# Will this change to a Trainium2 kernel pass its check?

The kernel runs 3 model parts in a row (beit, qwen317, starcoder3) on the 8 cores of one Trainium2 chip. It is written with Tile and Bass and kept as a source tree under src/, which a build step joins into one file. The check builds it, runs it in the instruction-level simulator with the race detector on, and compares the outputs with a reference. The source before the change passes.

## The change

~~~diff
--- a/src/common/exchange.py
+++ b/src/common/exchange.py
@@ -15,13 +15,14 @@
         assert engines.bit_count() == ENGINES[rank], (arm, rank)
         for out, src in sends:
             k.nc.gpsimd.remote_dma(out(rank), src, k.sem[landed], k.sem["first_sent"], pid=first % CORES, routing_id=arm.pa.rid, dma_engine_mask=engines)
-def first_waits(k, engine, landed, count, sent=0):
+def first_waits(k, engine, landed, sent=0):
     for arm in engine.switch_core_id(n=128):
         rank = arm.logical % CORES
         if sent:
             engine.wait_ge(k.sem["first_sent"], sent * ENGINES[rank])
         if rank == 0:
-            engine.wait_ge(k.sem[landed], count * FIRST)
+            for name, count in landed.items():
+                engine.wait_ge(k.sem[name], count * FIRST)
         elif not sent:
             engine.nop()
 
--- a/src/main.py
+++ b/src/main.py
@@ -31,6 +31,11 @@
 LOCAL = [*stream.names(), *counts.SEMS, *consts.SEMS, *b_load.SEMS, *b_fold.SEMS, *b_ln1.SEMS, *b_attn.SEMS, *b_oproj.SEMS, *b_mlp.SEMS, *b_tail.SEMS,
          *q_load.SEMS, *q_qkv.SEMS, *q_attn.SEMS, *q_oproj.SEMS, *mlp.SEMS, *s_norm.SEMS, *s_mlp.SEMS]
 REMOTE = [*b_attn.REMOTE, *b_oproj.REMOTE, *b_mlp.REMOTE, *b_tail.REMOTE, *q_oproj.REMOTE, *mlp.REMOTE, *s_norm.REMOTE, *s_mlp.REMOTE]
+def store(k, n):
+    for a in range(2):
+        out = k.outs[n][a * 128 : (a + 1) * 128, :].rearrange("(r q) (j c) -> j q r c", q=16, j=8)
+        for j in range(8):
+            k.nc.sync.dma_start(out=out[j], in_=k.sb(f"y{n}_sb")[16 * j : 16 * j + 16, a, :, :])
 def tile_stack_beit_qwen317_starcoder3_kernel(tc, ins, outs):
     nc = tc.nc
     base = -(-nc.sbuf_base // 32) * 32
@@ -42,8 +47,6 @@
             plan.place(part)
         k = Kit(tc, ins, outs, plan)
         k.y0_all = nc.dram_tensor("y0_all", [640, 1024], BF)
-        k.y1_all = nc.dram_tensor("y1_all", [256, 2048], BF)
-        k.y2_all = nc.dram_tensor("y2_all", [256, 3072], BF)
         k.sem = sems.take(tc, LOCAL, REMOTE)
         used = [n for n in plan.tensors if n not in (*second.FIRST_USED, *third.FIRST_USED)]
         end1, end2, end3 = (k.sem[f"end{n}"] for n in (1, 2, 3))
@@ -54,20 +57,21 @@
             first.act(k)
             first.dve(k)
             first.pool(k)
-        with tc.tile_critical(name="hidden", done={(end2, 1): k.memory(second.USED), (end2, 2): [k.y0_all[:, :], k.y1_all[:, :]]}):
+        with tc.tile_critical(name="hidden", done={(end2, 1): k.memory(n for n in second.USED if n != "y1_sb"), (end2, 2): [k.y0_all[:, :], k.sb("y1_sb")[:]]}):
             second.sp(k)
             second.pe(k)
             second.act(k)
             second.dve(k)
             second.pool(k)
-        nc.sync.dma_start(out=outs[1][:, :], in_=k.y1_all[:, :])
         with tc.If(rank == 0):
-            nc.sync.dma_start(out=outs[0][:, :], in_=k.y0_all[:, :])
-        with tc.tile_critical(name="last", done={(end3, 1): [*k.memory(third.USED), k.y2_all[:, :]]}):
+            nc.sync.dma_start(out=outs[0][:, :], in_=k.y0_all[:, :], max_dma_last_dim=1024)
+            store(k, 1)
+        with tc.tile_critical(name="last", done={(end3, 1): k.memory(third.USED)}):
             third.sp(k)
             third.pe(k)
             third.act(k)
             third.dve(k)
             third.pool(k)
-        nc.sync.dma_start(out=outs[2][:, :], in_=k.y2_all[:, :])
+        with tc.If(rank == 0):
+            store(k, 2)
 
--- a/src/qwen/plan.py
+++ b/src/qwen/plan.py
@@ -17,7 +17,7 @@
     wide, _ = stack(ACTS, ("q_h_all", (128, 2, 8, 256), BF), ("q_h2_all", (128, 2, 8, 256), BF))
     turned = stack(ACTS + 8_192, ("q_hT0", (128, 16, 128), BF))[0] + stack(ACTS + 30_720, ("q_hT1", (128, 16, 128), BF))[0]
     part, _ = stack(ACTS + 30_720, ("q_part", (128, 2, 2048), BF))
-    acts, end = stack(ACTS + 40_960, ("q_x1T", (128, 2, 256), F32), ("q_h2T", (128, 2, 256), BF), ("q_y1T", (128, 2, 256), BF), ("q_y1", (128, 2, 256), BF),
+    acts, end = stack(ACTS + 40_960, ("q_x1T", (128, 2, 256), F32), ("q_h2T", (128, 2, 256), BF), ("q_y1T", (128, 2, 384), BF), ("q_y1", (128, 2, 256), BF),
                       *mlp.ROWS, ("r_sq", (128, 2, 256), F32), ("r_g", (128, 2, 384), F32), ("r_tok", (128, 2, 64), F32), ("r_rs", (128, 2, 16), F32),
                       ("s_mom", (128, 2, 48), F32), ("s_h", (128, 2, 384), BF))
     assert end <= ACTS + 58_880, end - ACTS
--- a/src/sections/second.py
+++ b/src/sections/second.py
@@ -7,7 +7,7 @@
 from src.star import mlp as s_mlp
 from src.star import norm as s_norm
 Q, S = q_mlp.M, s_mlp.M
-FIRST_USED = ("q_recv", "q_y1T", "q_y1", "m_hid", "m_silu", "s_mom", "s_t", "s_h", "s_h_all", "s_wup", "s_wdown", "s_bd", "s_res", "s_part", "s_recv")
+FIRST_USED = ("q_recv", "q_y1T", "q_y1", "m_hid", "m_silu", "s_mom", "s_t", "s_h", "s_h_all", "s_wup", "s_wdown", "s_bd", "s_res", "s_part", "s_recv", "s_xa", "s_xb", "s_xr", "y1_sb")
 USED = (*FIRST_USED, "b_y0", "ident", "pick", "ones32", "twos32", "eps5", "eps6", "warm", "vecs2", "q_h2_all", "q_wgu", "q_wdown", "q_part", "q_x1T",
         "r_sq", "r_g", "r_tok", "r_rs")
 def pe(k):
@@ -59,11 +59,13 @@
     q_mlp.up_dve(k, 4)
     s_norm.moments_dve(k, 0)
     s_norm.norm_dve(k, 0)
+    s_norm.order_dve(k, 0)
     q_mlp.up_dve(k, 5)
     mlp.down_dve(k, Q, 1)
     s_norm.out_dve(k, 1)
     s_norm.moments_dve(k, 1)
     s_norm.norm_dve(k, 1)
+    s_norm.order_dve(k, 1)
     mlp.down_dve(k, S, 0)
 def pool(k):
     b_tail.rows_pool(k)
@@ -82,8 +84,6 @@
     for name, count in (("m_ed", 7), ("m_ea", 7), ("f_p", 6)):
         sp.wait_ge(k.sem[name], count)
     sp.nop().then_inc(k.sem["end2"], 1)
-    exchange.first_waits(k, sp, "y0_in", 5)
-    for name, count in (("y1_in", 64),):
-        sp.wait_ge(k.sem[name], count)
+    exchange.first_waits(k, sp, {"y0_in": 5, "y1_in": 2})
     sp.nop().then_inc(k.sem["end2"], 1)
 
--- a/src/sections/third.py
+++ b/src/sections/third.py
@@ -1,9 +1,9 @@
 from src.common import exchange, mlp
 from src.star import mlp as s_mlp
 S = s_mlp.M
-FIRST_USED = ("s_y2",)
-USED = ("spread", "vecs2", "m_hid", "s_h_all", "s_wup", "s_wdown", "s_part", "s_recv", "s_res", "s_y2")
-SENDS = {"a_sent": 5, "h_sent": 4, "d_sent": 5, "y_sent": 4, "p_sent": 6, "sent": 14}
+FIRST_USED = ("s_y2", "y2_sb")
+USED = ("spread", "vecs2", "m_hid", "s_h_all", "s_wup", "s_wdown", "s_part", "s_recv", "s_res", *FIRST_USED)
+SENDS = {"a_sent": 5, "h_sent": 4, "d_sent": 5, "y_sent": 4, "p_sent": 6, "sent": 4}
 def pe(k):
     s_mlp.up_pe(k, 3)
     s_mlp.up_pe(k, 4)
@@ -25,10 +25,8 @@
     s_mlp.rows_pool(k, 1)
 def sp(k):
     sp = k.nc.sync
-    for a in range(2):
-        sp.wait_ge(k.sem[f"y2_in{a}"], 48)
     for name, n in SENDS.items():
         sp.wait_ge(k.sem[name], n * exchange.SENT)
-    exchange.first_waits(k, sp, "y0_in", 5, sent=5)
+    exchange.first_waits(k, sp, {"y2_in": 2}, sent=9)
     sp.nop().then_inc(k.sem["end3"], 1)
 
--- a/src/star/load.py
+++ b/src/star/load.py
@@ -3,7 +3,7 @@
 from src.qwen.load import END as QWEN_END
 WUP = QWEN_END
 BDOWN = WUP + CHUNKS
-WDOWN = BDOWN + 3
+WDOWN = BDOWN + 1
 END = WDOWN + 2 * CHUNKS
 def loads(k):
     out = []
@@ -11,9 +11,8 @@
     for c in range(CHUNKS):
         at = slice(c * CHUNK, (c + 1) * CHUNK)
         out.append((k.sb("s_wup")[:, :, at], up[:, :, at], free))
-    bias = k.ins["starcoder3_b_down"][:].rearrange("(n j c) -> n j c", n=3, j=8)
-    for n in range(3):
-        out.append((k.sb("s_bd")[:, n, :], bias[n].unsqueeze(1).to_broadcast([8, 16, 128]), None))
+    bias = k.ins["starcoder3_b_down"][:].rearrange("(j c) -> j c", j=8)
+    out.append((k.sb("s_bd")[:], bias.unsqueeze(1).to_broadcast([8, 16, 384]), None))
     down = rows(k, "starcoder3_w_down")
     windows = (("m_u", 4), ("p_in0", 16)), (("m_u", 6), ("h3_in0", 16)), (("p_in1", 16),)
     for m in range(2 * CHUNKS):
--- a/src/star/mlp.py
+++ b/src/star/mlp.py
@@ -5,8 +5,8 @@
 from src.star import load
 from src.star.config import FT
 SEMS = ("z_b", "z_p", "z_y")
-REMOTE = ("y2_in0", "y2_in1")
-PLACES = 3
+REMOTE = ("y2_in",)
+BLOCK = 384
 class M:
     down, down_load, part, recv = "s_wdown", load.WDOWN, "s_part", "s_recv"
     unit, half, first, chunks, sent = 6, 2, 8, 6, 64
@@ -32,31 +32,23 @@
     op.then_inc(s["m_h"], 1)
 def bias_pool(k, a):
     nc, s = k.nc.gpsimd, k.sem
-    for n in range(PLACES):
-        stream.landed(k, nc, load.BDOWN + n)
-    nc.wait_ge(s["f_rows"], a + 1)
-    for n in range(PLACES):
-        y1 = k.sb("q_y1")[:, a, n % 2 * 128 : n % 2 * 128 + 128]
-        nc.tensor_tensor(k.sb("s_res")[:, a, n, :], y1, k.sb("s_bd")[:, n, :], ADD).then_inc(s["z_b"], 1)
+    stream.landed(k, nc, load.BDOWN)
+    nc.wait_ge(s["f_rows"], 2 * a + 2)
+    nc.tensor_tensor(k.sb("s_res")[:, a, :], k.sb("s_xr")[:, a, :], k.sb("s_bd")[:], ADD).then_inc(s["z_b"], 1)
 def sum_pe(k, a):
     nc, s, recv = k.nc.tensor, k.sem, k.sb("s_recv")[:, a, :]
     nc.wait_ge(s[f"p_in{2 + a}"], exchange.LANDED)
     nc.wait_ge(*((s["z_y"], 1) if a else (s["f_d"], 12)))
-    for n in range(PLACES):
-        for j in range(8):
-            sel = k.sb("spread")[:, 112 - 16 * j : 240 - 16 * j]
-            at = (8 * n + j) * 128
-            mm = nc.matmul(k.bank(3)[:, n * 128 : (n + 1) * 128], sel, recv[:, at : at + 128], start=j == 0, stop=j == 7)
+    for j in range(8):
+        sel = k.sb("spread")[:, 112 - 16 * j : 240 - 16 * j]
+        mm = nc.matmul(k.bank(3)[:, 0:BLOCK], sel, recv[:, j * BLOCK : (j + 1) * BLOCK], start=j == 0, stop=j == 7)
     mm.then_inc(s["z_p"], 1)
 def rows_dve(k, a):
     nc, s = k.nc.vector, k.sem
-    nc.wait_ge(s["z_b"], PLACES * (a + 1))
+    nc.wait_ge(s["z_b"], a + 1)
     nc.wait_ge(s["z_p"], a + 1)
-    ps = k.bank(3)[:, 0 : PLACES * 128].rearrange("p (n c) -> p n c", n=PLACES)
-    nc.tensor_tensor(k.sb("s_y2")[:, a, :, :], ps, k.sb("s_res")[:, a, :, :], ADD).then_inc(s["z_y"], 1)
+    nc.tensor_tensor(k.sb("s_y2")[:, a, :], k.bank(3)[:, 0:BLOCK], k.sb("s_res")[:, a, :], ADD).then_inc(s["z_y"], 1)
 def rows_pool(k, a):
     k.nc.gpsimd.wait_ge(k.sem["z_y"], a + 1)
-    for n in range(PLACES):
-        out = k.y2_all[a * 128 : (a + 1) * 128, n * 1024 : (n + 1) * 1024]
-        exchange.spread(k, out, k.sb("s_y2")[:, a, n, :], "R (j q) c -> S (R q) (j c)", f"y2_in{a}", "sent", q=16)
+    exchange.to_first(k, [(lambda rank: k.sb("y2_sb")[:, a, rank, :], k.sb("s_y2")[:, a, :])], "y2_in")
 
--- a/src/star/norm.py
+++ b/src/star/norm.py
@@ -3,15 +3,16 @@
 from src.common.counts import ROOT_STAR, STAT_STAR
 from src.common.kit import ACT, ADD, FREE, MUL, SUB
 from src.star.config import D, FT, WRAP
-SEMS = ("f_p", "f_d", "f_sq", "f_rows")
+SEMS = ("f_p", "f_d", "f_sq", "f_x", "f_rows")
 REMOTE = ("h3_in0", "h3_in1", "y1_in")
+ROWS, RES = 256, 384
 def sum_pe(k, a):
     nc, s = k.nc.tensor, k.sem
     nc.wait_ge(s[f"p_in{a}"], exchange.LANDED)
     nc.wait_ge(*((s["f_d"], 4) if a else (s["root"], ROOT_STAR)))
     rows.add_up(k, k.bank(3), k.sb("q_recv")[:, a, :], WRAP).then_inc(s["f_p"], 1)
 def out_dve(k, a):
-    nc, s, y1 = k.nc.vector, k.sem, k.sb("q_y1T")[:, a, :]
+    nc, s, y1 = k.nc.vector, k.sem, k.sb("q_y1T")[:, a, 0:256]
     nc.wait_ge(s["f_p"], 3 * a + 1)
     nc.tensor_tensor(y1, k.bank(3)[:, 0:256], k.sb("q_x1T")[:, a, :], ADD).then_inc(s["f_d"], 1)
     nc.wait_ge(s["f_d"], 8 * a + 1)
@@ -23,15 +24,21 @@
 def out_act(k, a):
     nc, s = k.nc.scalar, k.sem
     nc.wait_ge(s["f_d"], 8 * a + 1)
-    nc.activation(k.sb("r_sq")[:, a, :], k.sb("q_y1T")[:, a, :], ACT.Square).then_inc(s["f_sq"], 1)
+    nc.activation(k.sb("r_sq")[:, a, :], k.sb("q_y1T")[:, a, 0:256], ACT.Square).then_inc(s["f_sq"], 1)
+def order_dve(k, a):
+    nc, s, y1 = k.nc.vector, k.sem, k.sb("q_y1T")[:, a, :]
+    nc.tensor_copy(y1[:, 256:384], y1[:, 0:128]).then_inc(s["f_x"], 1)
+    if a:
+        nc.wait_ge(s["f_rows"], 2)
+    nc.tensor_copy(k.sb("s_xa")[:].rearrange("p (t j q) -> p t j q", t=2, q=16), y1[:, 0:256].rearrange("p (j t q) -> p t j q", t=2, q=16))
+    nc.wait_ge(s["f_x"], 2 * a + 1)
+    nc.tensor_copy(k.sb("s_xb")[:].rearrange("p (t j q) -> p t j q", t=3, q=16), y1.rearrange("p (j t q) -> p t j q", t=3, q=16)).then_inc(s["f_x"], 1)
 def rows_pe(k, a):
-    nc, s = k.nc.tensor, k.sem
-    nc.wait_ge(s["f_d"], 8 * a + 1)
-    if a:
-        nc.wait_ge(s["f_rows"], a)
-    for n in range(2):
-        at = slice(n * 128, (n + 1) * 128)
-        t = nc.transpose(k.bank_bf(2)[:, at], k.sb("q_y1T")[:, a, at], k.sb("ident")[:])
+    nc, s, ps = k.nc.tensor, k.sem, k.bank_bf(2)
+    nc.wait_ge(s["f_x"], 2 * a + 2)
+    for n in range(5):
+        src = k.sb("s_xa")[:, n * 128 : (n + 1) * 128] if n < 2 else k.sb("s_xb")[:, (n - 2) * 128 : (n - 1) * 128]
+        t = nc.transpose(ps[:, n * 128 : (n + 1) * 128], src, k.sb("ident")[:])
     t.then_inc(s["f_p"], 1)
 def total_pe(k, a):
     nc, s, tok = k.nc.tensor, k.sem, k.sb("r_tok")[:, a, :]
@@ -41,12 +48,11 @@
 def rows_act(k, a):
     nc, s = k.nc.scalar, k.sem
     nc.wait_ge(s["f_p"], 3 * a + 3)
-    nc.activation(k.sb("q_y1")[:, a, :], k.bank_bf(2)[:, 0:256], ACT.Copy).then_inc(s["f_rows"], 1)
+    nc.activation(k.sb("q_y1")[:, a, :], k.bank_bf(2)[:, 0:ROWS], ACT.Copy).then_inc(s["f_rows"], 1)
+    nc.activation(k.sb("s_xr")[:, a, :], k.bank_bf(2)[:, ROWS : ROWS + RES], ACT.Copy).then_inc(s["f_rows"], 1)
 def rows_pool(k, a):
-    k.nc.gpsimd.wait_ge(k.sem["f_rows"], a + 1)
-    for n in range(2):
-        out = k.y1_all[a * 128 : (a + 1) * 128, n * 1024 : (n + 1) * 1024]
-        exchange.spread(k, out, k.sb("q_y1")[:, a, n * 128 : (n + 1) * 128], "R (j q) c -> S (R q) (j c)", "y1_in", "sent", q=16)
+    k.nc.gpsimd.wait_ge(k.sem["f_rows"], 2 * a + 1)
+    exchange.to_first(k, [(lambda rank: k.sb("y1_sb")[:, a, rank, :], k.sb("q_y1")[:, a, :])], "y1_in")
 def moments_dve(k, a):
     nc, s, ps = k.nc.vector, k.sem, k.bank(3)
     mean, sq, var = (k.sb("s_mom")[:, a, n * 16 : (n + 1) * 16] for n in range(3))
@@ -61,7 +67,7 @@
     nc.wait_ge(s["f_d"], 8 * a + 4)
     nc.activation(k.sb("r_rs")[:, a, :], k.sb("s_mom")[:, a, 32:48], ACT.Sqrt, bias=k.sb("eps5")[:]).then_inc(s["root"], 1)
 def norm_dve(k, a):
-    nc, s, rs, y1 = k.nc.vector, k.sem, k.sb("r_rs")[:, a, :], k.sb("q_y1T")[:, a, :]
+    nc, s, rs, y1 = k.nc.vector, k.sem, k.sb("r_rs")[:, a, :], k.sb("q_y1T")[:, a, 0:256]
     t, g, h = k.sb("s_t")[:, a, :], k.sb("r_g")[:, a, :], k.sb("s_h")[:, a, :]
     nc.tensor_tensor(rows.tiles(t), rows.tiles(y1), rows.each_tile(k.sb("s_mom")[:, a, 0:16], WRAP), SUB).then_inc(s["f_d"], 1)
     nc.wait_ge(s["root"], ROOT_STAR + a + 1)
--- a/src/star/plan.py
+++ b/src/star/plan.py
@@ -2,12 +2,15 @@
 from src.common.kit import BF, F32
 from src.common.layout import ACTS, W1, W2
 def plan():
-    up, end = stack(W1, ("s_wup", (128, 24, 768), BF), ("s_bd", (128, 3, 128), BF), ("s_res", (128, 2, 3, 128), F32))
+    up, end = stack(W1, ("s_wup", (128, 24, 768), BF), ("s_bd", (128, 384), BF), ("s_res", (128, 2, 384), F32),
+                    ("s_xa", (128, 256), BF), ("s_xb", (128, 384), BF), ("s_xr", (128, 2, 384), BF))
     assert end <= W2
-    recv, end = stack(W2 + 8_192, ("s_recv", (128, 2, 3072), BF), ("s_y2", (128, 2, 3, 128), BF), ("s_t", (128, 2, 256), F32))
+    recv, end = stack(W2 + 8_192, ("s_recv", (128, 2, 3072), BF), ("s_y2", (128, 2, 384), BF), ("s_t", (128, 2, 256), F32))
     assert end <= W2 + 24_576
     down, _ = stack(W2 + 24_576, ("s_wdown", (128, 6, 3072), BF))
+    outs, end = stack(W2 + 73_728, ("y1_sb", (128, 2, 8, 256), BF), ("y2_sb", (128, 2, 8, 384), BF))
+    assert end <= ACTS
     wide, end = stack(ACTS + 16_384, ("s_h_all", (128, 2, 8, 384), BF), ("s_part", (128, 2, 3072), BF))
     assert end == ACTS + 40_960
-    return up + recv + down + wide
+    return up + recv + down + outs + wide
 
~~~

## Review

The diff places y1_sb and y2_sb at W2 + 73_728 and moves the row sends to exchange.to_first, with first_waits now taking a dictionary. This look at src/common/exchange.py, the file of the first hunk, asks how to_first and first_waits count increments, which ranks send, and what FIRST and SENT are worth.

~~~text
$ cat -n src/common/exchange.py | sed -n '1,60p'
1	from concourse.replica_groups import get_dma_mask_from_physical, logical_to_physical_core_id
2	from src.common.kit import CORES
3	LANDED, SENT = 16, 16
4	ENGINES = (16, 16, 16, 16, 8, 8, 8, 8)
5	FIRST = sum(ENGINES)
6	def spread(k, out, src, pattern, landed, sent, **sizes):
7	    k.nc.gpsimd.remote_dma_broadcast_einops(out, src, k.sem[landed], k.sem[sent], repeat=pattern, sizes=sizes or None)
8	def scatter(k, out, src, pattern, landed, sent, **sizes):
9	    k.nc.gpsimd.remote_dma_broadcast_einops(out, src, k.sem[landed], k.sem[sent], rearrange=pattern, sizes=sizes or None)
10	def to_first(k, sends, landed):
11	    for arm in k.nc.gpsimd.switch_core_id(n=128):
12	        rank = arm.logical % CORES
13	        first = logical_to_physical_core_id(arm.logical - rank, arm.node_id_4)
14	        engines = get_dma_mask_from_physical(arm.pa.phys, first)
15	        assert engines.bit_count() == ENGINES[rank], (arm, rank)
16	        for out, src in sends:
17	            k.nc.gpsimd.remote_dma(out(rank), src, k.sem[landed], k.sem["first_sent"], pid=first % CORES, routing_id=arm.pa.rid, dma_engine_mask=engines)
18	def first_waits(k, engine, landed, count, sent=0):
19	    for arm in engine.switch_core_id(n=128):
20	        rank = arm.logical % CORES
21	        if sent:
22	            engine.wait_ge(k.sem["first_sent"], sent * ENGINES[rank])
23	        if rank == 0:
24	            engine.wait_ge(k.sem[landed], count * FIRST)
25	        elif not sent:
26	            engine.nop()
~~~

exchange.py lines 4-26 show FIRST is the sum of ENGINES, every rank including 0 sends through to_first, and rank 0 alone waits for arrivals. The diff puts order_dve in sections/second.py; this look there asks what stands ahead of rows_pe, rows_act and order_dve on PE, ACT and DVE, so whether the new f_x wait can block.

~~~text
$ cat -n src/sections/second.py | sed -n '1,80p'
1	from src.beit import tail as b_tail
2	from src.beit.load import END as BEIT_END
3	from src.common import exchange, mlp, stream
4	from src.qwen import load as q_load
5	from src.qwen import mlp as q_mlp
6	from src.star import load as s_load
7	from src.star import mlp as s_mlp
8	from src.star import norm as s_norm
9	Q, S = q_mlp.M, s_mlp.M
10	FIRST_USED = ("q_recv", "q_y1T", "q_y1", "m_hid", "m_silu", "s_mom", "s_t", "s_h", "s_h_all", "s_wup", "s_wdown", "s_bd", "s_res", "s_part", "s_recv")
11	USED = (*FIRST_USED, "b_y0", "ident", "pick", "ones32", "twos32", "eps5", "eps6", "warm", "vecs2", "q_h2_all", "q_wgu", "q_wdown", "q_part", "q_x1T",
12	        "r_sq", "r_g", "r_tok", "r_rs")
13	def pe(k):
14	    for u in (0, 1, 2):
15	        q_mlp.up_pe(k, u)
16	    mlp.down_pe(k, Q, 0)
17	    q_mlp.up_pe(k, 3)
18	    s_norm.sum_pe(k, 0)
19	    q_mlp.up_pe(k, 4)
20	    s_norm.total_pe(k, 0)
21	    q_mlp.up_pe(k, 5)
22	    mlp.down_pe(k, Q, 1)
23	    s_norm.rows_pe(k, 0)
24	    s_mlp.up_pe(k, 0)
25	    s_mlp.up_pe(k, 1)
26	    s_norm.sum_pe(k, 1)
27	    s_mlp.up_pe(k, 2)
28	    s_norm.total_pe(k, 1)
29	    mlp.down_pe(k, S, 0)
30	    s_norm.rows_pe(k, 1)
31	def act(k):
32	    k.warm("Silu", 3)
33	    for u in (0, 1, 2):
34	        q_mlp.up_act(k, u)
35	    mlp.down_act(k, Q, 0)
36	    q_mlp.up_act(k, 3)
37	    s_norm.out_act(k, 0)
38	    q_mlp.up_act(k, 4)
39	    s_norm.root_act(k, 0)
40	    k.warm("Silu", 6)
41	    q_mlp.up_act(k, 5)
42	    mlp.down_act(k, Q, 1)
43	    s_norm.rows_act(k, 0)
44	    k.warm("Gelu_apprx_tanh", 4)
45	    for u in (0, 1):
46	        s_mlp.up_act(k, u)
47	    s_norm.out_act(k, 1)
48	    s_mlp.up_act(k, 2)
49	    s_norm.root_act(k, 1)
50	    k.warm("Gelu_apprx_tanh", 5)
51	    mlp.down_act(k, S, 0)
52	    s_norm.rows_act(k, 1)
53	def dve(k):
54	    for u in (0, 1, 2):
55	        q_mlp.up_dve(k, u)
56	    mlp.down_dve(k, Q, 0)
57	    q_mlp.up_dve(k, 3)
58	    s_norm.out_dve(k, 0)
59	    q_mlp.up_dve(k, 4)
60	    s_norm.moments_dve(k, 0)
61	    s_norm.norm_dve(k, 0)
62	    q_mlp.up_dve(k, 5)
63	    mlp.down_dve(k, Q, 1)
64	    s_norm.out_dve(k, 1)
65	    s_norm.moments_dve(k, 1)
66	    s_norm.norm_dve(k, 1)
67	    mlp.down_dve(k, S, 0)
68	def pool(k):
69	    b_tail.rows_pool(k)
70	    mlp.down_pool(k, Q, 0)
71	    s_norm.norm_pool(k, 0)
72	    mlp.down_pool(k, Q, 1)
73	    s_norm.rows_pool(k, 0)
74	    s_mlp.bias_pool(k, 0)
75	    s_norm.norm_pool(k, 1)
76	    mlp.down_pool(k, S, 0)
77	    s_norm.rows_pool(k, 1)
78	    s_mlp.bias_pool(k, 1)
79	def sp(k):
80	    sp = k.nc.sync
~~~

second.py lines 20-23, 39-43 and 56-63 put total_pe, root_act and norm_dve ahead of rows_pe and rows_act for half 0, so no wait cycle shows there. Lines 56 and 63 name mlp.down_dve from src/common/mlp.py; this look asks which PSUM banks, tiles and ROWS sizes that file uses.

~~~text
$ cat -n src/common/mlp.py | sed -n '1,75p'
1	from src.common import exchange, stream
2	from src.common.kit import ACT, BF
3	CHUNKS, CHUNK = 3, 256
4	SEMS = ("m_u", "m_s", "m_h", "m_d", "m_ed", "m_ea", "p_sent")
5	REMOTE = ("p_in0", "p_in1", "p_in2", "p_in3")
6	ROWS = [("m_hid", (128, 2, 6, 128), BF), ("m_silu", (128, 2, CHUNK), BF)]
7	def free(k, engine, M, u):
8	    if u % CHUNKS == 0 and M.first:
9	        engine.wait_ge(k.sem["m_d"], M.before * (u // CHUNKS + 1))
10	def down_pe(k, M, a):
11	    nc, s = k.nc.tensor, k.sem
12	    nc.wait_ge(s["m_h"], M.unit + CHUNKS * (a + 1))
13	    for c in range(M.chunks):
14	        n = M.first + M.chunks * a + c
15	        if c >= 4:
16	            nc.wait_ge(s["m_ea" if c % 2 else "m_ed"], (n - 4) // 2 + 1)
17	        elif c == 0 and n:
18	            nc.wait_ge(s["m_ed"], n // 2)
19	            nc.wait_ge(s["m_ea"], n // 2)
20	        for m in range(6):
21	            if a == 0 and c == 0:
22	                stream.landed(k, nc, M.down_load + m)
23	            mm = nc.matmul(k.bank(4 + c % 4), k.sb("m_hid")[:, a, m, :], k.sb(M.down)[:, m, c * 512 : (c + 1) * 512], start=m == 0, stop=m == 5)
24	        mm.then_inc(s["m_d"], 1)
25	def down_dve(k, M, a):
26	    empty(k, k.nc.vector, M, a, 0)
27	def down_act(k, M, a):
28	    empty(k, k.nc.scalar, M, a, 1)
29	def empty(k, engine, M, a, odd):
30	    s = k.sem
31	    if M.sent:
32	        engine.wait_ge(s["p_sent"], M.sent)
33	    for c in range(odd, M.chunks, 2):
34	        engine.wait_ge(s["m_d"], M.first + M.chunks * a + c + 1)
35	        out, ps = k.sb(M.part)[:, a, c * 512 : (c + 1) * 512], k.bank(4 + c % 4)
36	        if odd:
37	            engine.activation(out, ps, ACT.Copy).then_inc(s["m_ea"], 1)
38	        else:
39	            engine.tensor_copy(out, ps).then_inc(s["m_ed"], 1)
40	def down_pool(k, M, a):
41	    nc, s, n = k.nc.gpsimd, k.sem, M.first + M.chunks * (a + 1)
42	    nc.wait_ge(s["m_ed"], n // 2)
43	    nc.wait_ge(s["m_ea"], n // 2)
44	    exchange.scatter(k, k.sb(M.recv)[:, a, :], k.sb(M.part)[:, a, :], "R (S q) c -> S (R q) c", f"p_in{M.half + a}", "p_sent")
~~~

common/mlp.py lines 6, 23 and 35 answer: down_pe and empty use banks 4 to 7, and ROWS is m_hid and m_silu. The diff enlarges q_y1T in src/qwen/plan.py; this look there asks which offsets the qwen tensors take and which lie near W1, W2 + 73_728 and the shifted tiles.

~~~text
$ cat -n src/qwen/plan.py | sed -n '1,30p'
1	from src.common import mlp
2	from src.common.arena import stack
3	from src.common.kit import BF, F32
4	from src.common.layout import ACTS, TAIL, W1, W2
5	def plan():
6	    weights, end = stack(W2, ("q_wqkv", (128, 16, 512), BF), ("q_wo", (128, 2, 2048), BF), ("q_wgu", (128, 3, 2, 16, 256), BF), ("q_wdown", (128, 6, 2048), BF))
7	    assert end == ACTS
8	    early, end = stack(TAIL, ("q_ss", (16, 2), F32), ("q_ss_all", (128, 2), F32), ("q_cs", (128, 2, 2, 64), BF), ("q_gn", (128, 2, 128), BF))
9	    attn, end = stack(W1, ("q_tab", (128, 2, 4, 3, 64), F32), ("q_un", (128, 2, 512), F32), ("q_rope", (128, 2, 4, 3, 64), F32), ("q_junk", (128, 3, 128), BF),
10	                      ("q_qk", (128, 2, 3, 128), BF), ("q_qkT", (128, 2, 3, 128), BF), ("q_v", (128, 2, 128), BF), ("q_p", (128, 2, 2, 256), BF),
11	                      ("q_pT", (128, 2, 4, 128), BF), ("q_mixT", (128, 2, 2, 128), BF), ("q_small", (128, 64), F32))
12	    assert end <= W1 + 27_136, end - W1
13	    handed, _ = stack(W1 + 27_136, ("b_hg", (128, 2, 256), BF))
14	    recv, end = stack(W1 + 35_328, ("q_recv_o", (128, 2, 2048), BF))
15	    assert end == W2
16	    recv2, _ = stack(W2, ("q_recv", (128, 2, 2048), BF))
17	    wide, _ = stack(ACTS, ("q_h_all", (128, 2, 8, 256), BF), ("q_h2_all", (128, 2, 8, 256), BF))
18	    turned = stack(ACTS + 8_192, ("q_hT0", (128, 16, 128), BF))[0] + stack(ACTS + 30_720, ("q_hT1", (128, 16, 128), BF))[0]
19	    part, _ = stack(ACTS + 30_720, ("q_part", (128, 2, 2048), BF))
20	    acts, end = stack(ACTS + 40_960, ("q_x1T", (128, 2, 256), F32), ("q_h2T", (128, 2, 256), BF), ("q_y1T", (128, 2, 256), BF), ("q_y1", (128, 2, 256), BF),
21	                      *mlp.ROWS, ("r_sq", (128, 2, 256), F32), ("r_g", (128, 2, 384), F32), ("r_tok", (128, 2, 64), F32), ("r_rs", (128, 2, 16), F32),
22	                      ("s_mom", (128, 2, 48), F32), ("s_h", (128, 2, 384), BF))
23	    assert end <= ACTS + 58_880, end - ACTS
24	    return weights + early + attn + handed + recv + recv2 + wide + turned + part + acts
~~~

The listing of src/qwen/plan.py and the hunk of src/star/plan.py show ACTS, W1 and W2 as imports from src/common/layout.py. This grep over src asks for each line that uses W1, W2 or ACTS, to find the values and any other tenants of W2 + 73_728 and the bytes after s_res.

~~~text
$ grep -rnE '\b(W1|W2|ACTS)\b' src
src/qwen/plan.py:4:from src.common.layout import ACTS, TAIL, W1, W2
src/qwen/plan.py:6:    weights, end = stack(W2, ("q_wqkv", (128, 16, 512), BF), ("q_wo", (128, 2, 2048), BF), ("q_wgu", (128, 3, 2, 16, 256), BF), ("q_wdown", (128, 6, 2048), BF))
src/qwen/plan.py:7:    assert end == ACTS
src/qwen/plan.py:9:    attn, end = stack(W1, ("q_tab", (128, 2, 4, 3, 64), F32), ("q_un", (128, 2, 512), F32), ("q_rope", (128, 2, 4, 3, 64), F32), ("q_junk", (128, 3, 128), BF),
src/qwen/plan.py:12:    assert end <= W1 + 27_136, end - W1
src/qwen/plan.py:13:    handed, _ = stack(W1 + 27_136, ("b_hg", (128, 2, 256), BF))
src/qwen/plan.py:14:    recv, end = stack(W1 + 35_328, ("q_recv_o", (128, 2, 2048), BF))
src/qwen/plan.py:15:    assert end == W2
src/qwen/plan.py:16:    recv2, _ = stack(W2, ("q_recv", (128, 2, 2048), BF))
src/qwen/plan.py:17:    wide, _ = stack(ACTS, ("q_h_all", (128, 2, 8, 256), BF), ("q_h2_all", (128, 2, 8, 256), BF))
src/qwen/plan.py:18:    turned = stack(ACTS + 8_192, ("q_hT0", (128, 16, 128), BF))[0] + stack(ACTS + 30_720, ("q_hT1", (128, 16, 128), BF))[0]
src/qwen/plan.py:19:    part, _ = stack(ACTS + 30_720, ("q_part", (128, 2, 2048), BF))
src/qwen/plan.py:20:    acts, end = stack(ACTS + 40_960, ("q_x1T", (128, 2, 256), F32), ("q_h2T", (128, 2, 256), BF), ("q_y1T", (128, 2, 256), BF), ("q_y1", (128, 2, 256), BF),
src/qwen/plan.py:23:    assert end <= ACTS + 58_880, end - ACTS
src/main.py:12:from src.common.layout import CONSTS, W1
src/main.py:40:        assert end <= W1, end
src/common/layout.py:2:W1 = 3_328
src/common/layout.py:3:W2 = W1 + 43_520
src/common/layout.py:4:ACTS = W2 + 98_304
src/common/layout.py:5:TAIL = ACTS + 66_176
src/beit/plan.py:3:from src.common.layout import ACTS, TAIL, W1
src/beit/plan.py:5:    weights, _ = stack(W1, ("b_toep", (128, 2, 1152), BF), ("b_wqkv", (128, 3, 8, 128), BF), ("b_wo", (128, 8, 1024), BF),
src/beit/plan.py:7:    folded, _ = stack(W1 + 35_328, ("b_wf", (128, 3, 8, 128), BF), ("b_bvb", (128, 128), F32), ("b_vrow", (1, 128), F32), ("b_one", (1, 128), F32),
src/beit/plan.py:9:    weights2, _ = stack(ACTS + 40_960, ("b_p", (128, 3, 640), BF))
src/beit/plan.py:10:    packs, _ = stack(ACTS + 55_296, ("vec_rows0", (128, 128), BF), ("vec_rows1", (128, 128), BF), ("vec_rows2", (128, 128), BF))
src/beit/plan.py:11:    first, _ = stack(ACTS, ("b_x", (128, 5, 1024), BF), ("b_hT", (128, 8, 640), BF))
src/beit/plan.py:12:    attn, end = stack(ACTS + 20_480, ("b_qT", (128, 2, 640), BF), ("b_kT", (128, 640), BF), ("b_v", (128, 5, 128), BF),
src/beit/plan.py:14:    assert end <= ACTS + 30_720
src/beit/plan.py:15:    ring, _ = stack(ACTS + 30_720, ("b_h", (128, 5, 1024), BF))
src/beit/plan.py:16:    mlp, _ = stack(ACTS, ("b_h2T_all", (128, 8, 8, 80), BF), ("b_recv", (128, 5, 1024), BF), ("b_part", (128, 5, 1024), BF),
src/beit/plan.py:18:    keep, end = stack(ACTS + 40_960, ("b_x1", (80, 1024), F32), ("b_xb", (80, 1024), F32), ("b_bo", (80, 1024), BF),
src/beit/plan.py:24:    assert end <= TAIL, end - ACTS
src/star/plan.py:3:from src.common.layout import ACTS, W1, W2
src/star/plan.py:5:    up, end = stack(W1, ("s_wup", (128, 24, 768), BF), ("s_bd", (128, 3, 128), BF), ("s_res", (128, 2, 3, 128), F32))
src/star/plan.py:6:    assert end <= W2
src/star/plan.py:7:    recv, end = stack(W2 + 8_192, ("s_recv", (128, 2, 3072), BF), ("s_y2", (128, 2, 3, 128), BF), ("s_t", (128, 2, 256), F32))
src/star/plan.py:8:    assert end <= W2 + 24_576
src/star/plan.py:9:    down, _ = stack(W2 + 24_576, ("s_wdown", (128, 6, 3072), BF))
src/star/plan.py:10:    wide, end = stack(ACTS + 16_384, ("s_h_all", (128, 2, 8, 384), BF), ("s_part", (128, 2, 3072), BF))
src/star/plan.py:11:    assert end == ACTS + 40_960
~~~

Both lines answer: qwen/plan.py line 6 with layout.py lines 3-4 puts q_wgu to W2 + 73_728 and q_wdown from there to ACTS, so y1_sb and y2_sb share bytes with q_wdown, whose reads are line 23 of common/mlp.py. q_mlp.M came from src/qwen/mlp.py; this look asks what Q sets and what up_pe waits on.

~~~text
$ cat -n src/qwen/mlp.py | sed -n '1,60p'
1	from src.common import exchange, stream
2	from src.common.kit import ACT, MUL
3	from src.common.mlp import CHUNK, CHUNKS
4	from src.qwen import load
5	from src.qwen.config import FT
6	class M:
7	    down, down_load, part, recv = "q_wdown", load.WDOWN, "q_part", "q_recv"
8	    unit, half, first, chunks, sent = 0, 0, 0, 4, 32
9	def up_pe(k, u):
10	    nc, s, a, c = k.nc.tensor, k.sem, u // CHUNKS, u % CHUNKS
11	    if a == 0:
12	        stream.landed(k, nc, load.WGU + 2 * c)
13	        stream.landed(k, nc, load.WGU + 2 * c + 1)
14	    if c == 0:
15	        nc.wait_ge(s[f"h2_in{a}"], exchange.LANDED)
16	    if u >= 2:
17	        nc.wait_ge(s["m_h"], u - 1)
18	    for n in range(4):
19	        for j in range(FT):
20	            w = k.sb("q_wgu")[:, c, n // 2, j, n % 2 * 128 : n % 2 * 128 + 128]
21	            mm = nc.matmul(k.bank(u % 2)[:, n * 128 : (n + 1) * 128], w, k.sb("q_h2_all")[:, a, :, j * 16 : (j + 1) * 16], start=j == 0, stop=j == FT - 1)
22	    mm.then_inc(s["m_u"], 1)
23	def up_act(k, u):
24	    nc, s = k.nc.scalar, k.sem
25	    nc.wait_ge(s["m_u"], u + 1)
26	    if u >= 2:
27	        nc.wait_ge(s["m_h"], u - 1)
28	    nc.activation(k.sb("m_silu")[:, u % 2, :], k.bank(u % 2)[:, 0:CHUNK], ACT.Silu).then_inc(s["m_s"], 1)
29	def up_dve(k, u):
30	    nc, s, a, c = k.nc.vector, k.sem, u // CHUNKS, u % CHUNKS
31	    nc.wait_ge(s["m_s"], u + 1)
32	    out = k.sb("m_hid")[:, a, 2 * c : 2 * c + 2, :].rearrange("p m t -> p (m t)")
33	    nc.tensor_tensor(out, k.bank(u % 2)[:, CHUNK : 2 * CHUNK], k.sb("m_silu")[:, u % 2, :], MUL).then_inc(s["m_h"], 1)
~~~

The layout facts stand, and hazards opened are: y1_sb and y2_sb over q_wdown, bank 2 widened to 640 columns, f_rows now two per half, and q_y1T shifting tiles. The diff edits src/star/norm.py; this look asks which waits a sender passes before rows_pool of half 0, and whether any needs rank 0 to finish reading q_wdown.

~~~text
$ cat -n src/star/norm.py | sed -n '1,80p'
1	from src.common import exchange, rows
2	from src.common.consts import column
3	from src.common.counts import ROOT_STAR, STAT_STAR
4	from src.common.kit import ACT, ADD, FREE, MUL, SUB
5	from src.star.config import D, FT, WRAP
6	SEMS = ("f_p", "f_d", "f_sq", "f_rows")
7	REMOTE = ("h3_in0", "h3_in1", "y1_in")
8	def sum_pe(k, a):
9	    nc, s = k.nc.tensor, k.sem
10	    nc.wait_ge(s[f"p_in{a}"], exchange.LANDED)
11	    nc.wait_ge(*((s["f_d"], 4) if a else (s["root"], ROOT_STAR)))
12	    rows.add_up(k, k.bank(3), k.sb("q_recv")[:, a, :], WRAP).then_inc(s["f_p"], 1)
13	def out_dve(k, a):
14	    nc, s, y1 = k.nc.vector, k.sem, k.sb("q_y1T")[:, a, :]
15	    nc.wait_ge(s["f_p"], 3 * a + 1)
16	    nc.tensor_tensor(y1, k.bank(3)[:, 0:256], k.sb("q_x1T")[:, a, :], ADD).then_inc(s["f_d"], 1)
17	    nc.wait_ge(s["f_d"], 8 * a + 1)
18	    tok = k.sb("r_tok")[:, a, :].rearrange("p (h s q) -> p s h q", h=2, q=16)
19	    halves = y1.rearrange("p (h n q) -> p h q n", h=2, q=16)
20	    nc.tensor_reduce(tok[:, 0, :, :], halves, axis=FREE, op=ADD)
21	    nc.wait_ge(s["f_sq"], a + 1)
22	    nc.tensor_reduce(tok[:, 1, :, :], k.sb("r_sq")[:, a, :].rearrange("p (h n q) -> p h q n", h=2, q=16), axis=FREE, op=ADD).then_inc(s["stat"], 1)
23	def out_act(k, a):
24	    nc, s = k.nc.scalar, k.sem
25	    nc.wait_ge(s["f_d"], 8 * a + 1)
26	    nc.activation(k.sb("r_sq")[:, a, :], k.sb("q_y1T")[:, a, :], ACT.Square).then_inc(s["f_sq"], 1)
27	def rows_pe(k, a):
28	    nc, s = k.nc.tensor, k.sem
29	    nc.wait_ge(s["f_d"], 8 * a + 1)
30	    if a:
31	        nc.wait_ge(s["f_rows"], a)
32	    for n in range(2):
33	        at = slice(n * 128, (n + 1) * 128)
34	        t = nc.transpose(k.bank_bf(2)[:, at], k.sb("q_y1T")[:, a, at], k.sb("ident")[:])
35	    t.then_inc(s["f_p"], 1)
36	def total_pe(k, a):
37	    nc, s, tok = k.nc.tensor, k.sem, k.sb("r_tok")[:, a, :]
38	    nc.wait_ge(s["stat"], STAT_STAR + a + 1)
39	    nc.matmul(k.bank(3)[:, 256:288], k.sb("twos32")[:].to_broadcast([128, 128]), tok[:, 0:32], start=True, stop=False)
40	    nc.matmul(k.bank(3)[:, 256:288], k.sb("ones32")[:].to_broadcast([128, 128]), tok[:, 32:64], start=False, stop=True).then_inc(s["f_p"], 1)
41	def rows_act(k, a):
42	    nc, s = k.nc.scalar, k.sem
43	    nc.wait_ge(s["f_p"], 3 * a + 3)
44	    nc.activation(k.sb("q_y1")[:, a, :], k.bank_bf(2)[:, 0:256], ACT.Copy).then_inc(s["f_rows"], 1)
45	def rows_pool(k, a):
46	    k.nc.gpsimd.wait_ge(k.sem["f_rows"], a + 1)
47	    for n in range(2):
48	        out = k.y1_all[a * 128 : (a + 1) * 128, n * 1024 : (n + 1) * 1024]
49	        exchange.spread(k, out, k.sb("q_y1")[:, a, n * 128 : (n + 1) * 128], "R (j q) c -> S (R q) (j c)", "y1_in", "sent", q=16)
50	def moments_dve(k, a):
51	    nc, s, ps = k.nc.vector, k.sem, k.bank(3)
52	    mean, sq, var = (k.sb("s_mom")[:, a, n * 16 : (n + 1) * 16] for n in range(3))
53	    nc.wait_ge(s["f_p"], 3 * a + 2)
54	    nc.tensor_scalar(mean, ps[:, 256:272], 1.0 / D, 0.0, MUL, ADD).then_inc(s["f_d"], 1)
55	    nc.wait_ge(s["f_d"], 8 * a + 2)
56	    nc.tensor_tensor(sq, mean, mean, MUL).then_inc(s["f_d"], 1)
57	    nc.wait_ge(s["f_d"], 8 * a + 3)
58	    nc.scalar_tensor_tensor(var, ps[:, 272:288], 1.0 / D, sq, MUL, SUB).then_inc(s["f_d"], 1)
59	def root_act(k, a):
60	    nc, s = k.nc.scalar, k.sem
61	    nc.wait_ge(s["f_d"], 8 * a + 4)
62	    nc.activation(k.sb("r_rs")[:, a, :], k.sb("s_mom")[:, a, 32:48], ACT.Sqrt, bias=k.sb("eps5")[:]).then_inc(s["root"], 1)
63	def norm_dve(k, a):
64	    nc, s, rs, y1 = k.nc.vector, k.sem, k.sb("r_rs")[:, a, :], k.sb("q_y1T")[:, a, :]
65	    t, g, h = k.sb("s_t")[:, a, :], k.sb("r_g")[:, a, :], k.sb("s_h")[:, a, :]
66	    nc.tensor_tensor(rows.tiles(t), rows.tiles(y1), rows.each_tile(k.sb("s_mom")[:, a, 0:16], WRAP), SUB).then_inc(s["f_d"], 1)
67	    nc.wait_ge(s["root"], ROOT_STAR + a + 1)
68	    nc.reciprocal(rs, rs).then_inc(s["flip"], 1)
69	    nc.wait_ge(s["flip"], ROOT_STAR + a + 1)
70	    nc.wait_ge(s["f_d"], 8 * a + 5)
71	    nc.tensor_tensor(rows.tiles(t), rows.tiles(t), rows.each_tile(rs, WRAP), MUL).then_inc(s["f_d"], 1)
72	    nc.wait_ge(s["f_d"], 8 * a + 6)
73	    for lo, hi in ((0, WRAP), (WRAP, FT)):
74	        gain = rows.each_token(column(k, "starcoder3_g_m", lo, hi - lo), hi - lo)
75	        op = nc.tensor_tensor(rows.tiles(g[:, lo * 16 : hi * 16]), rows.tiles(t[:, 0 : (hi - lo) * 16]), gain, MUL)
76	    op.then_inc(s["f_d"], 1)
77	    nc.wait_ge(s["f_d"], 8 * a + 7)
78	    nc.tensor_tensor(rows.tiles(h), rows.tiles(g), rows.each_token(column(k, "starcoder3_b_m", 0, FT), FT), ADD).then_inc(s["f_d"], 1)
79	def norm_pool(k, a):
80	    k.nc.gpsimd.wait_ge(k.sem["f_d"], 8 * a + 8)
~~~

norm.py lines 29, 43, 46 and second.py lines 21-23, 72-73 show the sender passes no arrival from rank 0 later than h2_in1 and p_in0 before half 0 leaves. The to_first send goes through remote_dma; this grep in lib asks how the detector orders remote writes, by clocks or by time, and where.

~~~text
$ grep -rnE 'race_detect|RaceDetect|happens.before|vector.clock|data race|race detector' lib/concourse
(library or docs, not printed)
~~~

The diff widens rows_pe from bank_bf(2) columns 0:256 to 0:640. This grep over src asks which lines use bank( and bank_bf( so that other users of bank 2 can be compared.

~~~text
$ grep -rnE 'bank(_bf)?\(|f_rows|"first_sent"|max_dma_last_dim' src
src/qwen/mlp.py:21:            mm = nc.matmul(k.bank(u % 2)[:, n * 128 : (n + 1) * 128], w, k.sb("q_h2_all")[:, a, :, j * 16 : (j + 1) * 16], start=j == 0, stop=j == FT - 1)
src/qwen/mlp.py:28:    nc.activation(k.sb("m_silu")[:, u % 2, :], k.bank(u % 2)[:, 0:CHUNK], ACT.Silu).then_inc(s["m_s"], 1)
src/qwen/mlp.py:33:    nc.tensor_tensor(out, k.bank(u % 2)[:, CHUNK : 2 * CHUNK], k.sb("m_silu")[:, u % 2, :], MUL).then_inc(s["m_h"], 1)
src/qwen/attn.py:12:        t = nc.transpose(k.bank_bf(2)[:, h * 128 : (h + 1) * 128], k.sb("q_qk")[:, a, h, :], k.sb("ident")[:])
src/qwen/attn.py:20:        ps = k.bank(3)[:, g * 256 : g * 256 + 128 * (a + 1)]
src/qwen/attn.py:35:            t = nc.transpose(k.bank_bf(4)[:, at : at + 128], k.sb("q_p")[:, a, g, c * 128 : (c + 1) * 128], k.sb("ident")[:])
src/qwen/attn.py:45:            mm = nc.matmul(k.bank(5)[:, g * 128 : (g + 1) * 128], k.sb("q_v")[:, c, :], k.sb("q_pT")[:, a, g * (a + 1) + c, :], start=c == 0, stop=c == a)
src/qwen/attn.py:50:    nc.tensor_copy(k.sb("q_qkT")[:, a, :, :], k.bank_bf(2)[:, 0:384].rearrange("p (h t) -> p h t", h=3)).then_inc(s["q_td"], 1)
src/qwen/attn.py:57:    nc.tensor_reduce(mx, k.bank(3)[:, 0:512].rearrange("p (g r) -> p g r", g=2)[:, :, 0 : 128 * (a + 1)], axis=FREE, op=MAX, negate=True).then_inc(s["q_sd"], 1)
src/qwen/attn.py:66:        nc.activation(k.sb("q_p")[:, a, g, 0 : 128 * (a + 1)], k.bank(3)[:, g * 256 : g * 256 + 128 * (a + 1)], ACT.Exp, bias=small[:, MX + n : MX + n + 1],
src/qwen/attn.py:80:    nc.tensor_copy(k.sb("q_pT")[:, a, 0:n, :], k.bank_bf(4)[:, 0 : n * 128].rearrange("p (n t) -> p n t", n=n)).then_inc(s["q_pe"], 1)
src/qwen/attn.py:84:    nc.activation(k.sb("q_mixT")[:, a, :, :], k.bank(5)[:, 0:256].rearrange("p (g t) -> p g t", g=2), ACT.Copy).then_inc(s["q_me"], 1)
src/qwen/qkv.py:31:        mm = nc.matmul(k.bank(a), k.sb(f"q_hT{a}")[:, j, :], k.sb("q_wqkv")[:, j, :], start=j == 0, stop=j == FT - 1)
src/qwen/qkv.py:46:    nc.activation(k.sb("q_un")[:, a, :], k.bank(a), ACT.Copy, scale=small[:, RS + a : RS + a + 1]).then_inc(s["q_un"], 1)
src/qwen/oproj.py:19:            mm = nc.matmul(k.bank(4 + c), k.sb("q_mixT")[:, a, g, :], k.sb("q_wo")[:, g, c * 512 : (c + 1) * 512], start=g == 0, stop=g == 1)
src/qwen/oproj.py:26:        k.nc.vector.tensor_copy(k.sb("q_part")[:, a, c * 512 : (c + 1) * 512], k.bank(4 + c)).then_inc(k.sem["x_ed"], 1)
src/qwen/oproj.py:32:        k.nc.scalar.activation(k.sb("q_part")[:, a, c * 512 : (c + 1) * 512], k.bank(4 + c), ACT.Copy).then_inc(k.sem["x_ea"], 1)
src/qwen/oproj.py:45:    rows.add_up(k, k.bank(3), k.sb("q_recv_o")[:, a, :], FT).then_inc(s["x_p"], 1)
src/qwen/oproj.py:49:    nc.matmul(k.bank(3)[:, 256:272], k.sb("ones32")[:].to_broadcast([128, 128]), k.sb("r_tok")[:, a, 0:16], start=True, stop=True).then_inc(s["x_p"], 1)
src/qwen/oproj.py:54:    nc.tensor_tensor(x1.rearrange("p (n c) -> p n c", n=2), k.bank(3)[:, 0:256].rearrange("p (n c) -> p n c", n=2), y0, ADD).then_inc(s["x_d"], 1)
src/qwen/oproj.py:65:    nc.activation(k.sb("r_rs")[:, a, :], k.bank(3)[:, 256:272], ACT.Sqrt, bias=k.sb("eps6")[:], scale=1.0 / D).then_inc(s["root"], 1)
src/common/clock.py:4:        k.nc.tensor.matmul(k.bank(bank), ident, ident.unsqueeze(1).to_broadcast([128, 4, 128]), start=True, stop=True)
src/common/kit.py:18:    def bank(self, b, n=1):
src/common/kit.py:20:    def bank_bf(self, b, n=1):
src/common/kit.py:21:        return self.bank(b, n).bitcast(BF)
src/common/mlp.py:23:            mm = nc.matmul(k.bank(4 + c % 4), k.sb("m_hid")[:, a, m, :], k.sb(M.down)[:, m, c * 512 : (c + 1) * 512], start=m == 0, stop=m == 5)
src/common/mlp.py:35:        out, ps = k.sb(M.part)[:, a, c * 512 : (c + 1) * 512], k.bank(4 + c % 4)
src/common/counts.py:1:SEMS = ("root", "flip", "stat", "sent", "first_sent", "end1", "end2", "end3")
src/common/consts.py:45:    return k.bank_bf(PLACE[p][0])[:, PLACE[p][1] : PLACE[p][1] + WIDTH[p]]
src/common/exchange.py:17:            k.nc.gpsimd.remote_dma(out(rank), src, k.sem[landed], k.sem["first_sent"], pid=first % CORES, routing_id=arm.pa.rid, dma_engine_mask=engines)
src/common/exchange.py:22:            engine.wait_ge(k.sem["first_sent"], sent * ENGINES[rank])
src/beit/tail.py:17:        mm = nc.matmul(bank(k, a)[:, j * 16 : (j + 1) * 16], k.sb("b_recv")[:, a, j * 128 : (j + 1) * 128], k.sb("pick")[:, 0:16], start=True, stop=True)
src/beit/tail.py:19:def bank(k, a):
src/beit/tail.py:20:    return k.bank((0, 1, 3, 4, 5)[a])
src/beit/tail.py:27:    nc.tensor_tensor(tmp, bank(k, a)[:, 0:128].rearrange("p (j q) -> p j q", q=16), scale, MUL).then_inc(s["t_d"], 1)
src/beit/tail.py:39:        mm = nc.matmul(k.bank(4 + a)[0:16, 0:1], k.sb("b_ysq")[:, a, j * 16 : (j + 1) * 16], k.sb("ones")[:, 0:1], start=j == 0, stop=j == FT - 1)
src/beit/tail.py:44:    nc.activation(k.sb("q_ss")[:, a : a + 1], k.bank(4 + a)[0:16, 0:1], ACT.Copy).then_inc(s["t_a"], 1)
src/beit/tail.py:64:    nc.transpose(k.bank_bf(a % 2)[:, 0:128], k.sb("b_y0T")[:, a, :], k.sb("ident")[:]).then_inc(s["t_p"], 1)
src/beit/tail.py:68:    nc.activation(k.sb("b_y0")[:, a, :], k.bank_bf(a % 2)[:, 0:128], ACT.Copy).then_inc(s["t_a"], 1)
src/beit/mlp.py:24:                    mm = nc.matmul(k.bank(2 * m + n)[:, 0 : (a1 - a0) * 128], k.sb("b_wup")[:, j, m * 128 : (m + 1) * 128], rhs, start=j == 0, stop=j == FT - 1)
(86 lines in all)
~~~

The lib grep showed sender clocks at lines 75 and 186 of race_detector.pyi, likely order by clocks; the bank grep printed 40 of 86 lines, so bank 2's list is incomplete. The main.py hunk passes max_dma_last_dim, absent from those lines; this grep asks whether lib's dma_start accepts it, which decides a refusal.

~~~text
$ grep -rnE max_dma_last_dim lib/concourse/bass.py
(nothing)
~~~

The lib grep pointed to lib/concourse/race_detector.pyi line 75 for sender clocks and line 112 for the RaceDetector class. This look reads there to ask whether a remote write is judged by clocks carried through semaphores, so that a lucky arrival time would not excuse y1_sb landing over q_wdown.

~~~text
$ cat -n lib/concourse/race_detector.pyi | sed -n '66,145p'
(library or docs, not printed)
~~~

The grep of bass.py found no max_dma_last_dim, so it did not show where the argument is accepted; race_detector.pyi lines 73-75 show a remote DMA carries its sender engine's clock to receivers. This grep over the whole of lib/concourse asks whether max_dma_last_dim exists anywhere, to separate a refusal from a race.

~~~text
$ grep -rnE max_dma_last_dim lib/concourse
(library or docs, not printed)
~~~

The grep answers: max_dma_last_dim is declared in bass_primitives_rust.pyi line 410, bass_core_rust.pyi line 749 and mybir.pyi, so the argument likely builds. What stays open: other tenants of the shifted tiles in beit/plan.py, and the rest of bank 2's users. The question for this check: does y1_sb over q_wdown decide the result?

## Verdict

1. The change sends y1 rows into y1_sb on rank 0 instead of DRAM y1_all, which shared no SBUF.
2. qwen/plan.py 6-7 with layout.py 3-4: q_wqkv 16,384 + q_wo 8,192 + q_wgu 49,152 = 73,728, so q_wdown starts at W2 + 73,728, exactly where y1_sb starts. Half 0 of y1_sb (8 x 256 x 2 = 4,096 bytes) covers q_wdown m=0 (2,048 x 2 = 4,096).
3. common/mlp.py 20-23: down_pe(Q, 1) reads m=0 in each chunk.
4. A sender reaches rows_pool(0) through its own down_pe(Q, 1), rows_pe(0) and rows_act(0) (second.py 22-23, 42-43, 72-73). From rank 0 it has needed p_in0 and h2_in1 (norm.py 10, qwen/mlp.py 15), both sent before rank 0 ends down_pe(Q, 1). p_in1 is first awaited on PE at second.py 26. Nothing printed orders rank 0's reads before the remote write: this likely fires.
5. Half 1 follows p_in1 and y2_sb follows p_in2, so both come after those reads.
6. Closed: f_x and f_rows block no engine (second.py 20-23, 39-43, 60-63; order_dve(1) needs only rows_act(0)); first_sent 5+2+2=9; sent 14-4-6=4; s_xa to s_xr end at W1 + 43,520 = W2; the q_y1T stack ends at 58,368, below 58,880.
7. Open, weighed lower: beit tenants under the shifted tiles, remaining bank 2 users, stream load indices.

Forecast: data race.

## The check

~~~text
tile_stack_beit_qwen317_starcoder3.py: 36 modules, 1658 lines
E   concourse.bass_interp.WorkerRaceCondition: Worker process crashed during simulation: 1 (exit code 1)
E   Worker 1 raised bass_rust.RaceCondition: Multi-core race on timed_kernel/y1_sb_211: prior op issued by core 0, current op issued by core 1 (detected on core 0)
E   WRITE(timed_kernel/y1_sb_211) without proper synchronization with prior op READ(timed_kernel/q_wdown_165) which is core 0 PE instruction #1129, but this WRITE is only synchronized with core 0 PE instructions through #918.
E   Prior Instruction I-2632 :  PE Matmult wait:S[m_ea]>=2 out=[dt.float32@psum_all_set+2048:[[4096, 128], [1, 512]]] in=[dt.bfloat16@timed_kernel/q_wdown_165_set:[[12288, 128], [1, 512]], dt.bfloat16@timed_kernel/m_hid_193_set+768:[[1536, 128], [1, 128]]] start_tensor_calc=True stop_tensor_calc=False tile_size=(128, 128) tile_position=(0, 0)  layer=timed_kernel
E   Current Instruction I-3824 :  PL RemoteDMAHostgenTriggerAnt out=[dt.bfloat16@timed_kernel/y1_sb_211_set+256:[[4096, 128], [1, 256]]] in=[dt.bfloat16@timed_kernel/q_y1_192_set:[[512, 128], [1, 256]]] local_sem_update=SyncUpdate(sync_type='semaphore', id=111, ant_name='first_sent', update_mode='sem-add-imm', update_value=16, update_reg=None) dma_engine_masks=[65535] alu_ops=[0] n_srcs=[1] n_dsts=[1] dst_core_ids=[4] dst_routing_ids=[0] dst_write_sems=[225] dst_write_sem_names=['y1_in'] src_core_ids=[256] src_read_sems=[256] src_read_sem_names=['']  layer=timed_kernel
E   Prior READ AP: PhysicalAccessPattern(ap=[[12288, 128], [1, 512]], offset=0, dtype=dt.bfloat16, dynamic_ap_info=None, memref='timed_kernel/q_wdown_165', memsetref='timed_kernel/q_wdown_165_set', shape_register=None, bass_ap=None)
E   Current WRITE AP: PhysicalAccessPattern(ap=[[4096, 128], [1, 256]], offset=256, dtype=dt.bfloat16, dynamic_ap_info=None, memref='timed_kernel/y1_sb_211', memsetref='timed_kernel/y1_sb_211_set', shape_register=None, bass_ap=None)
E   Shadow view of prior READ:1605
E   Shadow view of current WRITE:1770
E   Prior Instruction Traceback:
E     File "test_sim_stack_beit_qwen317_starcoder3.py", line 1161, in test_tile_stack_beit_qwen317_starcoder3
E       _rtest()
E     File "test_sim_stack_beit_qwen317_starcoder3.py", line 867, in test_tile_stack_beit_qwen317_starcoder3
E       _ret = tile_stack_beit_qwen317_starcoder3_kernel(tc, ins, outs)
E     File "src/main.py:62, in tile_stack_beit_qwen317_starcoder3_kernel
E       sections_second__pe(k)
E     File "src/sections/second.py:22, in sections_second__pe
E       common_mlp__down_pe(k, sections_second__Q, 1)
E     File "src/common/mlp.py:23, in common_mlp__down_pe
E       mm = nc.matmul(k.bank(4 + c % 4), k.sb("m_hid")[:, a, m, :], k.sb(M.down)[:, m, c * 512 : (c + 1) * 512], start=m == 0, stop=m == 5)
E   Current Instruction Traceback:
E     File "test_sim_stack_beit_qwen317_starcoder3.py", line 1161, in test_tile_stack_beit_qwen317_starcoder3
E       _rtest()
E     File "test_sim_stack_beit_qwen317_starcoder3.py", line 867, in test_tile_stack_beit_qwen317_starcoder3
E       _ret = tile_stack_beit_qwen317_starcoder3_kernel(tc, ins, outs)
E     File "src/main.py:65, in tile_stack_beit_qwen317_starcoder3_kernel
E       sections_second__pool(k)
E     File "src/sections/second.py:75, in sections_second__pool
E       star_norm__rows_pool(k, 0)
E     File "src/star/norm.py:55, in star_norm__rows_pool
E       common_exchange__to_first(k, [(lambda rank: k.sb("y1_sb")[:, a, rank, :], k.sb("q_y1")[:, a, :])], "y1_in")
E     File "src/common/exchange.py:17, in common_exchange__to_first
E       k.nc.gpsimd.remote_dma(out(rank), src, k.sem[landed], k.sem["first_sent"], pid=first % common_kit__CORES, routing_id=arm.pa.rid, dma_engine_mask=engines)
1 failed
~~~

## Finding the cause

The check answers the question: core 1's half 0 write to y1_sb (norm.py line 55) races with core 0's read of q_wdown in down_pe at mlp.py line 23. The open point from qwen/plan.py is the 512-byte shift; this look at src/beit/plan.py asks which beit tiles lie at ACTS + 40_960 onward and at ACTS.

~~~text
$ cat -n src/beit/plan.py | sed -n '1,30p'
1	from src.common.arena import stack
2	from src.common.kit import BF, F32
3	from src.common.layout import ACTS, TAIL, W1
4	def plan():
5	    weights, _ = stack(W1, ("b_toep", (128, 2, 1152), BF), ("b_wqkv", (128, 3, 8, 128), BF), ("b_wo", (128, 8, 1024), BF),
6	                       ("b_wup", (128, 8, 512), BF), ("b_wdown", (128, 4, 1024), BF))
7	    folded, _ = stack(W1 + 35_328, ("b_wf", (128, 3, 8, 128), BF), ("b_bvb", (128, 128), F32), ("b_vrow", (1, 128), F32), ("b_one", (1, 128), F32),
8	                      ("b_kb", (128, 1), F32))
9	    weights2, _ = stack(ACTS + 40_960, ("b_p", (128, 3, 640), BF))
10	    packs, _ = stack(ACTS + 55_296, ("vec_rows0", (128, 128), BF), ("vec_rows1", (128, 128), BF), ("vec_rows2", (128, 128), BF))
11	    first, _ = stack(ACTS, ("b_x", (128, 5, 1024), BF), ("b_hT", (128, 8, 640), BF))
12	    attn, end = stack(ACTS + 20_480, ("b_qT", (128, 2, 640), BF), ("b_kT", (128, 640), BF), ("b_v", (128, 5, 128), BF),
13	                      ("b_pT", (128, 2, 640), BF), ("b_mix", (128, 5, 128), BF), ("b_gb", (128, 2, 8), BF), ("b_g32", (128, 8), F32))
14	    assert end <= ACTS + 30_720
15	    ring, _ = stack(ACTS + 30_720, ("b_h", (128, 5, 1024), BF))
16	    mlp, _ = stack(ACTS, ("b_h2T_all", (128, 8, 8, 80), BF), ("b_recv", (128, 5, 1024), BF), ("b_part", (128, 5, 1024), BF),
17	                   ("b_hidT", (128, 4, 640), BF), ("b_h2", (80, 1024), BF), ("b_h2T", (128, 8, 80), BF))
18	    keep, end = stack(ACTS + 40_960, ("b_x1", (80, 1024), F32), ("b_xb", (80, 1024), F32), ("b_bo", (80, 1024), BF),
19	                      ("b_lsa", (80, 1024), BF), ("b_mixo", (80, 1024), BF), ("b_mixT", (128, 8, 80), BF), ("b_bv", (128, 128), BF),
20	                      ("b_xown", (80, 1024), BF), ("b_bn", (128, 5, 2, 6), F32), ("b_mv", (128, 5, 2), F32), ("b_rs", (128, 5), F32),
21	                      ("b_nmax", (128, 10), F32), ("b_sum", (128, 10), F32), ("b_rec", (128, 10), F32), ("b_q8", (128, 1), F32),
22	                      ("b_bdl", (128, 8), F32), ("b_lsmT", (128, 8), F32), ("b_xbT", (128, 5, 8, 16), F32), ("b_y0T", (128, 5, 128), BF),
23	                      ("b_ytmp", (128, 2, 8, 16), F32), ("b_ysq", (128, 2, 128), BF), ("b_y0", (128, 5, 128), BF))
24	    assert end <= TAIL, end - ACTS
25	    return weights + weights2 + packs + folded + first + attn + ring + mlp + keep
~~~

The failure does not name p_in1; common/mlp.py line 44 sends it from each core's Pool, rank 0's included, after down_pe of half 1 is emptied. This grep over src asks where p_in semaphores are declared, incremented and awaited, to see whether a wait for p_in1 ahead of the y1 send can block any engine.

~~~text
$ grep -rnE p_in src
src/common/mlp.py:5:REMOTE = ("p_in0", "p_in1", "p_in2", "p_in3")
src/common/mlp.py:44:    exchange.scatter(k, k.sb(M.recv)[:, a, :], k.sb(M.part)[:, a, :], "R (S q) c -> S (R q) c", f"p_in{M.half + a}", "p_sent")
src/star/norm.py:11:    nc.wait_ge(s[f"p_in{a}"], exchange.LANDED)
src/star/mlp.py:40:    nc.wait_ge(s[f"p_in{2 + a}"], exchange.LANDED)
src/star/load.py:17:    windows = (("m_u", 4), ("p_in0", 16)), (("m_u", 6), ("h3_in0", 16)), (("p_in1", 16),)
~~~

The race lies at rows_pool of half 0, called from second.py line 75. This grep over src asks for each user of q_wdown, y1_sb, y2_sb, s_xa, s_xb and s_xr in the changed tree, so that any other writer or reader of the shared bytes is known.

~~~text
$ grep -rnE 'q_wdown|y1_sb|y2_sb|_sb"|s_xa|s_xb|s_xr' src
src/qwen/mlp.py:7:    down, down_load, part, recv = "q_wdown", load.WDOWN, "q_part", "q_recv"
src/qwen/plan.py:6:    weights, end = stack(W2, ("q_wqkv", (128, 16, 512), BF), ("q_wo", (128, 2, 2048), BF), ("q_wgu", (128, 3, 2, 16, 256), BF), ("q_wdown", (128, 6, 2048), BF))
src/qwen/load.py:20:    out += [(k.sb("q_wdown")[:, m, :], down[:, m, :], handed) for m in range(6)]
src/main.py:38:            k.nc.sync.dma_start(out=out[j], in_=k.sb(f"y{n}_sb")[16 * j : 16 * j + 16, a, :, :])
src/main.py:60:        with tc.tile_critical(name="hidden", done={(end2, 1): k.memory(n for n in second.USED if n != "y1_sb"), (end2, 2): [k.y0_all[:, :], k.sb("y1_sb")[:]]}):
src/sections/third.py:4:FIRST_USED = ("s_y2", "y2_sb")
src/sections/second.py:10:FIRST_USED = ("q_recv", "q_y1T", "q_y1", "m_hid", "m_silu", "s_mom", "s_t", "s_h", "s_h_all", "s_wup", "s_wdown", "s_bd", "s_res", "s_part", "s_recv", "s_xa", "s_xb", "s_xr", "y1_sb")
src/sections/second.py:11:USED = (*FIRST_USED, "b_y0", "ident", "pick", "ones32", "twos32", "eps5", "eps6", "warm", "vecs2", "q_h2_all", "q_wgu", "q_wdown", "q_part", "q_x1T",
src/star/norm.py:33:    nc.tensor_copy(k.sb("s_xa")[:].rearrange("p (t j q) -> p t j q", t=2, q=16), y1[:, 0:256].rearrange("p (j t q) -> p t j q", t=2, q=16))
src/star/norm.py:35:    nc.tensor_copy(k.sb("s_xb")[:].rearrange("p (t j q) -> p t j q", t=3, q=16), y1.rearrange("p (j t q) -> p t j q", t=3, q=16)).then_inc(s["f_x"], 1)
src/star/norm.py:40:        src = k.sb("s_xa")[:, n * 128 : (n + 1) * 128] if n < 2 else k.sb("s_xb")[:, (n - 2) * 128 : (n - 1) * 128]
src/star/norm.py:52:    nc.activation(k.sb("s_xr")[:, a, :], k.bank_bf(2)[:, ROWS : ROWS + RES], ACT.Copy).then_inc(s["f_rows"], 1)
src/star/norm.py:55:    exchange.to_first(k, [(lambda rank: k.sb("y1_sb")[:, a, rank, :], k.sb("q_y1")[:, a, :])], "y1_in")
src/star/mlp.py:37:    nc.tensor_tensor(k.sb("s_res")[:, a, :], k.sb("s_xr")[:, a, :], k.sb("s_bd")[:], ADD).then_inc(s["z_b"], 1)
src/star/mlp.py:53:    exchange.to_first(k, [(lambda rank: k.sb("y2_sb")[:, a, rank, :], k.sb("s_y2")[:, a, :])], "y2_in")
src/star/plan.py:6:                    ("s_xa", (128, 256), BF), ("s_xb", (128, 384), BF), ("s_xr", (128, 2, 384), BF))
src/star/plan.py:11:    outs, end = stack(W2 + 73_728, ("y1_sb", (128, 2, 8, 256), BF), ("y2_sb", (128, 2, 8, 384), BF))
~~~

The s_bd load became one entry in src/star/load.py, so later load indices moved. This look at that file asks what windows and indices the loads of s_wdown, placed over q_wgu, now carry, and whether stream indices still match the BDOWN and WDOWN names.

~~~text
$ cat -n src/star/load.py | sed -n '1,30p'
1	from src.beit.load import rows
2	from src.common.mlp import CHUNK, CHUNKS
3	from src.qwen.load import END as QWEN_END
4	WUP = QWEN_END
5	BDOWN = WUP + CHUNKS
6	WDOWN = BDOWN + 1
7	END = WDOWN + 2 * CHUNKS
8	def loads(k):
9	    out = []
10	    up, free = rows(k, "starcoder3_w_up"), (("x_p", 3), ("y_sent", 64), ("h2_in1", 16))
11	    for c in range(CHUNKS):
12	        at = slice(c * CHUNK, (c + 1) * CHUNK)
13	        out.append((k.sb("s_wup")[:, :, at], up[:, :, at], free))
14	    bias = k.ins["starcoder3_b_down"][:].rearrange("(j c) -> j c", j=8)
15	    out.append((k.sb("s_bd")[:], bias.unsqueeze(1).to_broadcast([8, 16, 384]), None))
16	    down = rows(k, "starcoder3_w_down")
17	    windows = (("m_u", 4), ("p_in0", 16)), (("m_u", 6), ("h3_in0", 16)), (("p_in1", 16),)
18	    for m in range(2 * CHUNKS):
19	        out.append((k.sb("s_wdown")[:, m, :], down[:, m, :], windows[m // 2]))
20	    assert len(out) == END - WUP
21	    return out
~~~

star/load.py line 15 gives s_bd no window, and its one entry in place of three moves those of s_wdown (lines 18-19) two indices lower; q_wdown is read through mlp.py line 23 and p_in1 rises at mlp.py line 44. The landed call came from src/common/stream.py; this look asks how indices map to queues and waits.

~~~text
$ cat -n src/common/stream.py | sed -n '1,50p'
1	from src.common.sems import RING
2	def names():
3	    return [f"ring{n}" for n in range(RING)]
4	def issue(k, loads, first):
5	    sp = k.nc.sync
6	    for n, (out, src, credit) in enumerate(loads, first):
7	        if n >= RING:
8	            sp.wait_ge(k.sem[f"ring{n % RING}"], 16 * (n // RING))
9	        for name, count in credit or ():
10	            sp.wait_ge(k.sem[name], count)
11	        sp.dma_start(out=out, in_=src).then_inc(k.sem[f"ring{n % RING}"], 16)
12	def landed(k, engine, n):
13	    engine.wait_ge(k.sem[f"ring{n % RING}"], 16 * (n // RING + 1))
~~~

The p_in1 grep listed mlp.py line 44, norm.py line 11 and load.py line 17. This look at the changed src/star/norm.py asks for the exact lines of rows_pool, where a wait on p_in1 could order the y1 send of half 0 behind rank 0's reads.

~~~text
$ cat -n src/star/norm.py | sed -n '28,60p'
28	def order_dve(k, a):
29	    nc, s, y1 = k.nc.vector, k.sem, k.sb("q_y1T")[:, a, :]
30	    nc.tensor_copy(y1[:, 256:384], y1[:, 0:128]).then_inc(s["f_x"], 1)
31	    if a:
32	        nc.wait_ge(s["f_rows"], 2)
33	    nc.tensor_copy(k.sb("s_xa")[:].rearrange("p (t j q) -> p t j q", t=2, q=16), y1[:, 0:256].rearrange("p (j t q) -> p t j q", t=2, q=16))
34	    nc.wait_ge(s["f_x"], 2 * a + 1)
35	    nc.tensor_copy(k.sb("s_xb")[:].rearrange("p (t j q) -> p t j q", t=3, q=16), y1.rearrange("p (j t q) -> p t j q", t=3, q=16)).then_inc(s["f_x"], 1)
36	def rows_pe(k, a):
37	    nc, s, ps = k.nc.tensor, k.sem, k.bank_bf(2)
38	    nc.wait_ge(s["f_x"], 2 * a + 2)
39	    for n in range(5):
40	        src = k.sb("s_xa")[:, n * 128 : (n + 1) * 128] if n < 2 else k.sb("s_xb")[:, (n - 2) * 128 : (n - 1) * 128]
41	        t = nc.transpose(ps[:, n * 128 : (n + 1) * 128], src, k.sb("ident")[:])
42	    t.then_inc(s["f_p"], 1)
43	def total_pe(k, a):
44	    nc, s, tok = k.nc.tensor, k.sem, k.sb("r_tok")[:, a, :]
45	    nc.wait_ge(s["stat"], STAT_STAR + a + 1)
46	    nc.matmul(k.bank(3)[:, 256:288], k.sb("twos32")[:].to_broadcast([128, 128]), tok[:, 0:32], start=True, stop=False)
47	    nc.matmul(k.bank(3)[:, 256:288], k.sb("ones32")[:].to_broadcast([128, 128]), tok[:, 32:64], start=False, stop=True).then_inc(s["f_p"], 1)
48	def rows_act(k, a):
49	    nc, s = k.nc.scalar, k.sem
50	    nc.wait_ge(s["f_p"], 3 * a + 3)
51	    nc.activation(k.sb("q_y1")[:, a, :], k.bank_bf(2)[:, 0:ROWS], ACT.Copy).then_inc(s["f_rows"], 1)
52	    nc.activation(k.sb("s_xr")[:, a, :], k.bank_bf(2)[:, ROWS : ROWS + RES], ACT.Copy).then_inc(s["f_rows"], 1)
53	def rows_pool(k, a):
54	    k.nc.gpsimd.wait_ge(k.sem["f_rows"], 2 * a + 1)
55	    exchange.to_first(k, [(lambda rank: k.sb("y1_sb")[:, a, rank, :], k.sb("q_y1")[:, a, :])], "y1_in")
56	def moments_dve(k, a):
57	    nc, s, ps = k.nc.vector, k.sem, k.bank(3)
58	    mean, sq, var = (k.sb("s_mom")[:, a, n * 16 : (n + 1) * 16] for n in range(3))
59	    nc.wait_ge(s["f_p"], 3 * a + 2)
60	    nc.tensor_scalar(mean, ps[:, 256:272], 1.0 / D, 0.0, MUL, ADD).then_inc(s["f_d"], 1)
~~~

The send that raced stands in second.py's pool list after down_pool of half 1. This look at the changed src/sections/second.py asks for the exact order on Pool, so that a wait ahead of rows_pool of half 0 can be checked against the p_in1 senders.

~~~text
$ cat -n src/sections/second.py | sed -n '68,92p'
68	    s_norm.order_dve(k, 1)
69	    mlp.down_dve(k, S, 0)
70	def pool(k):
71	    b_tail.rows_pool(k)
72	    mlp.down_pool(k, Q, 0)
73	    s_norm.norm_pool(k, 0)
74	    mlp.down_pool(k, Q, 1)
75	    s_norm.rows_pool(k, 0)
76	    s_mlp.bias_pool(k, 0)
77	    s_norm.norm_pool(k, 1)
78	    mlp.down_pool(k, S, 0)
79	    s_norm.rows_pool(k, 1)
80	    s_mlp.bias_pool(k, 1)
81	def sp(k):
82	    sp = k.nc.sync
83	    stream.issue(k, s_load.loads(k), BEIT_END + q_load.END - q_load.WQKV)
84	    for name, count in (("m_ed", 7), ("m_ea", 7), ("f_p", 6)):
85	        sp.wait_ge(k.sem[name], count)
86	    sp.nop().then_inc(k.sem["end2"], 1)
87	    exchange.first_waits(k, sp, {"y0_in": 5, "y1_in": 2})
88	    sp.nop().then_inc(k.sem["end2"], 1)
~~~

norm.py lines 53-55 hold the send, and second.py lines 74-75 put down_pool of half 1 ahead of it on Pool, so a p_in1 wait there needs just sends that precede it. beit/plan.py with qwen/plan.py show beit tiles under the qwen tiles that moved, but not when they are read. Does a wait on p_in1 ahead of the y1 send cure the race and let the kernel pass?

The message names a write to y1_sb from core 1's Pool (norm.py line 55) against core 0's PE matmul reading q_wdown in down_pe for half 1 (mlp.py line 23). The change placed y1_sb at W2 + 73_728 (star/plan.py line 11), where q_wdown begins. Core 1 sends half 0 after its own down_pe, rows_pe and rows_act, but has from core 0 nothing later than the arrivals it awaited earlier, so it knows PE through #918 and not #1129. Core 0 announces the end of these reads by its half 1 scatter: down_pool waits m_ed and m_ea (mlp.py lines 42-43), then raises p_in1 (line 44). PE awaits p_in1 at norm.py line 11, after the rows of half 0, so the first y1 send lacks that order.

~~~diff
--- a/src/star/norm.py
+++ b/src/star/norm.py
@@ -52,6 +52,7 @@
     nc.activation(k.sb("s_xr")[:, a, :], k.bank_bf(2)[:, ROWS : ROWS + RES], ACT.Copy).then_inc(s["f_rows"], 1)
 def rows_pool(k, a):
     k.nc.gpsimd.wait_ge(k.sem["f_rows"], 2 * a + 1)
+    k.nc.gpsimd.wait_ge(k.sem["p_in1"], exchange.LANDED)
     exchange.to_first(k, [(lambda rank: k.sb("y1_sb")[:, a, rank, :], k.sb("q_y1")[:, a, :])], "y1_in")
 def moments_dve(k, a):
     nc, s, ps = k.nc.vector, k.sem, k.bank(3)
~~~

The y1 send of half 0 now follows the p_in1 arrivals from every core, so the write to y1_sb comes after core 0's reads of q_wdown. Pool blocks on sends that stand ahead of it on each Pool, so no cycle is expected. The check likely passes.

~~~text
tile_stack_beit_qwen317_starcoder3.py: 36 modules, 1659 lines
Relative error of output 0 in the simulator: 3.366e-03
Relative error of output 1 in the simulator: 4.791e-03
Relative error of output 2 in the simulator: 5.373e-03
1 passed
~~~

## Why

The change placed y1_sb at W2 + 73_728 (src/star/plan.py), where q_wdown starts by the sizes in src/qwen/plan.py. In rows_pool (src/star/norm.py) core 1 sent half 0 into core 0's y1_sb after a wait on its own f_rows, with nothing on that path covering core 0's reads of q_wdown in down_pe for half 1 (src/common/mlp.py line 23). The first run raised RaceCondition on that write and such a PE read. Core 0 sends its half 1 part, raising p_in1, after waits on m_ed and m_ea (lines 42-44). The second run added one line, a wait on p_in1 in rows_pool, and passed, bearing this out. In these runs the half 0 write over q_wdown's bytes raced without that wait and held with it; the source before the change sent those rows to the DRAM tensor y1_all.

Read before the verdict: src/common/exchange.py:1-60, src/sections/second.py:1-80, src/common/mlp.py:1-75, src/qwen/plan.py:1-30, src/qwen/mlp.py:1-60, src/star/norm.py:1-80, lib/concourse/race_detector.pyi:66-145.
